# Will this change to a Trainium2 kernel pass its check?

The kernel runs 3 model parts in a row (glmedge, zamba, falcon3) on the 8 cores of one Trainium2 chip. It is written with Tile and Bass and kept as a source tree under src/, which a build step joins into one file. The check builds it, runs it in the instruction-level simulator with the race detector on, and compares the outputs with a reference. The source before the change passes.

## The change

~~~diff
--- a/src/common/outputs.py
+++ b/src/common/outputs.py
@@ -20,7 +20,7 @@
 def store(k):
     for i in range(2):
         for b in range(3):
-            k.sp.dma_start(out=k.outs[i][b * 128:(b + 1) * 128, :], in_=k.stage[i][b][:, :])
+            k.sp.dma_start(out=k.outs[i][b * 128:(b + 1) * 128, :], in_=k.stage[i][b][:, :], max_dma_last_dim=512)
     k.sp.dma_start(out=k.outs[2][:, :], in_=k.t.yo[:])
 def done(k):
     s = k.s
--- a/src/glmedge/ffn.py
+++ b/src/glmedge/ffn.py
@@ -6,8 +6,8 @@
 def _x(k, c, b):
     return exchange.place(k, exchange.X1, b)[:, c // 2, c % 2 * 128:c % 2 * 128 + 128]
 def statistics(k, b):
+    k.act.preload_act_table_set(norm.TABLE)
     k.act.wait_ge(k.s.recv[exchange.X1][b], 16)
-    k.act.preload_act_table_set(norm.TABLE)
     norm.gathered(k, 3 + b, exchange.sums(k, exchange.X1, b), 2048, k.t.eps6)
 def spread(k, b):
     k.pe.wait_ge(k.s.own_act, 2)
--- a/src/glmedge/loads.py
+++ b/src/glmedge/loads.py
@@ -15,7 +15,7 @@
     out = [_rows(k, plan.WO, "w_o", slice(0, 256))]
     for i in range(3):
         cols = slice(i * 256, i * 256 + 256)
-        out += [_rows(k, plan.WGU + 2 * i, "w_gate", cols, after if i == 2 else None), _rows(k, plan.WGU + 2 * i + 1, "w_up", cols)]
+        out += [_rows(k, plan.WGU + 2 * i, "w_gate", cols, after if i == 1 else None), _rows(k, plan.WGU + 2 * i + 1, "w_up", cols)]
     of = _w(k, "w_down").rearrange("(j p) c -> p j c", p=128)
     for i in range(3):
         to = stream.view(k, plan.WD[i], 2, 2048)
--- a/src/schedule.py
+++ b/src/schedule.py
@@ -17,7 +17,7 @@
     vectors.angles(k)
     stream.emit(k, loads.first(k))
     vectors.load(k)
-    stream.emit(k, loads.rest(k) + zloads.early(k) + zloads.gate(k) + floads.keys(k) + zloads.last(k) + floads.loads(k) + floads.last(k))
+    stream.emit(k, loads.rest(k) + zloads.early(k) + zloads.gate(k) + floads.keys(k) + floads.loads(k) + floads.last(k))
     k.act.preload_act_table_set(norm.TABLE)
     consts.emit(k)
     prep.gain(k)
--- a/src/zamba/loads.py
+++ b/src/zamba/loads.py
@@ -13,13 +13,11 @@
     to = stream.view(k, plan.PG, 16, 128)
     out = [(plan.PG, (s.oproj_pe, 3), [(to[:, :, 64 * i:64 * i + 64], u[:, :, bass.ds(pair * 64 + c, 64)]) for i, c in enumerate((4096, 4352))])]
     out += _halves(k, plan.V, u[:, :, bass.ds(k.pid * 512, 512)], ((s.qkv_pe, 3), (s.ffn_pe, 3)))
+    of = k.ins["zamba_w_o"].rearrange("(j p) c -> p j c", p=128)
+    for i, slot in enumerate(plan.O):
+        to = stream.view(k, slot, 2, 2048)
+        out.append((slot, (s.ffn_pe, (7, 11)[i]), [(to[:, j], of[:, 2 * i + j]) for j in range(2)]))
     return out
 def gate(k):
     return _halves(k, plan.Z, k.ins["zamba_w_z"].rearrange("(k p) c -> p k c", p=128), ((k.s.recv[exchange.X2][2], 16), None))
-def last(k):
-    of, out = k.ins["zamba_w_o"].rearrange("(j p) c -> p j c", p=128), []
-    for i, slot in enumerate(plan.O):
-        to = stream.view(k, slot, 2, 2048)
-        out.append((slot, None, [(to[:, j], of[:, 2 * i + j]) for j in range(2)]))
-    return out
 
--- a/src/zamba/oproj.py
+++ b/src/zamba/oproj.py
@@ -20,8 +20,8 @@
     exchange.send(k, exchange.ZPART, b, t.m_part[:, (3 + b) % 2], s.part_sent[(3 + b) % 2])
 def add(k, b):
     t, s, cols, ps = k.t, k.s, slice(b * 128, (b + 1) * 128), k.bank[5]
+    k.act.preload_act_table_set(norm.TABLE)
     k.act.wait_ge(s.recv[exchange.ZPART][b], 16)
-    k.act.preload_act_table_set(norm.TABLE)
     norm.gathered(k, 9 + b, exchange.sums(k, exchange.ZPART, b), 4096, t.eps5)
     k.pe.wait_ge(s.recv[exchange.ZPART][b], 16)
     k.pe.wait_ge(s.ss_dve, 7 + b)
--- a/src/zamba/project.py
+++ b/src/zamba/project.py
@@ -22,8 +22,8 @@
         w = stream.view(k, plan.PG, 16, 128)
         matmul.run(k, k.bank[2 + b % 2][:, 0:128], [(w[:, c, :], _x(k, c, b)) for c in range(16)]).then_inc(s.zp_pe, 1)
 def statistics(k, b):
+    k.act.preload_act_table_set(norm.TABLE)
     k.act.wait_ge(k.s.recv[exchange.X2][b], 16)
-    k.act.preload_act_table_set(norm.TABLE)
     norm.gathered(k, 6 + b, exchange.sums(k, exchange.X2, b), 2048, k.t.eps5)
 def spread(k, b):
     if b > 0:
~~~

## Review

The diff moves the zamba_w_o loads from their place between floads.keys and floads.loads into early and gives them waits on s.ffn_pe at 7 and 11. This search asks where ffn_pe and the stream slots are defined, incremented and waited on over the whole of src/.

~~~text
$ grep -rnE 'ffn_pe|stream\.|plan\.(O|WGU|WD|WO)\b' src
src/schedule.py:18:    stream.emit(k, loads.first(k))
src/schedule.py:20:    stream.emit(k, loads.rest(k) + zloads.early(k) + zloads.gate(k) + floads.keys(k) + zloads.last(k) + floads.loads(k) + floads.last(k))
src/common/arena.py:13:KEYS = WEIGHTS + stream.LATE * stream.SLOT_BYTES
src/common/arena.py:21:    for plan in (consts.PLAN, vectors.PLAN, norm.PLAN, exchange.PLAN, stream.PLAN, outputs.PLAN, glmedge.PLAN, zamba.PLAN, falcon3.PLAN):
src/common/sems.py:9:    ffn_pe ffn_dve ffn_act down_pe down_dve down_act add_pe x2_dve x2_act
src/common/sems.py:22:    s.full = ring("full", stream.SLOTS)
src/zamba/project.py:5:    return stream.view(k, slots[c // 8], 8, 512)[:, c % 8, cols]
src/zamba/project.py:22:        w = stream.view(k, plan.PG, 16, 128)
src/zamba/loads.py:7:        to = stream.view(k, slot, 8, 512)
src/zamba/loads.py:13:    to = stream.view(k, plan.PG, 16, 128)
src/zamba/loads.py:15:    out += _halves(k, plan.V, u[:, :, bass.ds(k.pid * 512, 512)], ((s.qkv_pe, 3), (s.ffn_pe, 3)))
src/zamba/loads.py:21:    for i, slot in enumerate(plan.O):
src/zamba/loads.py:22:        to = stream.view(k, slot, 2, 2048)
src/zamba/oproj.py:7:        for slot in plan.O:
src/zamba/oproj.py:11:    weights = lambda j: stream.view(k, plan.O[j // 2], 2, 2048)[:, j % 2, :]
src/glmedge/down.py:8:            k.pe.wait_ge(s.full[plan.WD[i]], plan.FULL_WD[i])
src/glmedge/down.py:10:    weights = lambda j: stream.view(k, plan.WD[j // 2], 2, 2048)[:, j % 2, :]
src/glmedge/ffn.py:18:        k.pe.wait_ge(s.full[plan.WGU], 32)
src/glmedge/ffn.py:19:        k.pe.wait_ge(s.full[plan.WGU + 1], 32)
src/glmedge/ffn.py:23:        w = stream.view(k, plan.WGU + up, 16, 256)
src/glmedge/ffn.py:27:    last.then_inc(s.ffn_pe, 1)
src/glmedge/ffn.py:38:            k.pe.wait_ge(s.full[plan.WGU + j + up], 32)
src/glmedge/ffn.py:39:        w, ps = stream.view(k, plan.WGU + j // 2 * 2 + up, 16, 256)[:, :, j % 2 * 128:j % 2 * 128 + 128], k.bank[BANKS[j][up]]
src/glmedge/ffn.py:42:        last.then_inc(s.ffn_pe, 1)
src/glmedge/ffn.py:54:    k.dve.wait_ge(s.ffn_pe, b + 1)
src/glmedge/ffn.py:62:        k.dve.wait_ge(s.ffn_pe, 2 * j + up)
src/glmedge/loads.py:6:    to, of = stream.view(k, slot, 16, 256), _w(k, name).rearrange("(k p) c -> p k c", p=128)
src/glmedge/loads.py:9:    to = stream.view(k, plan.WKV, 2, 16, 128)
src/glmedge/loads.py:11:    to, of = stream.view(k, plan.WQ, 16, 256), _w(k, "w_q").rearrange("(p k) c -> p k c", k=16)
src/glmedge/loads.py:15:    out = [_rows(k, plan.WO, "w_o", slice(0, 256))]
src/glmedge/loads.py:18:        out += [_rows(k, plan.WGU + 2 * i, "w_gate", cols, after if i == 2 else None), _rows(k, plan.WGU + 2 * i + 1, "w_up", cols)]
src/glmedge/loads.py:21:        to = stream.view(k, plan.WD[i], 2, 2048)
src/glmedge/loads.py:22:        out.append((plan.WD[i], (k.s.qkv_pe, 3), [(to[:, j], of[:, 2 * i + j]) for j in range(2)]))
src/glmedge/qkv.py:6:    kv, q = stream.view(k, plan.WKV, 2, 16, 128), stream.view(k, plan.WQ, 16, 256)
src/glmedge/oproj.py:9:    s, w = k.s, stream.view(k, plan.WO, 16, 256)
src/glmedge/oproj.py:11:        k.pe.wait_ge(s.full[plan.WO], 32)
src/falcon3/loads.py:7:        to = stream.view(k, slot, 8, 512)
src/falcon3/loads.py:16:        to = stream.view(k, slot, 8, 512)
src/falcon3/loads.py:19:        to = stream.view(k, slot, 16, 256)
src/falcon3/loads.py:24:    for i, slot in enumerate(plan.O):
(47 lines in all)
~~~

The search showed ffn_pe incremented at src/glmedge/ffn.py:27 and 42 and waited on at src/glmedge/ffn.py:54 and 62, with zamba/loads.py:15 also using it; it did not define the slots. This read asks in what order the ffn_pe increments come and what weights each one follows.

~~~text
$ cat -n src/glmedge/ffn.py | sed -n '1,75p'
1	from src.common import exchange, matmul, norm, stream
2	from src.common.types import AF, OP
3	from src.glmedge import plan
4	BLOCK_BANKS = (4, 6, 7)
5	BANKS = {2: (0, 1), 3: (2, 3), 4: (4, 6), 5: (0, 1)}
6	def _x(k, c, b):
7	    return exchange.place(k, exchange.X1, b)[:, c // 2, c % 2 * 128:c % 2 * 128 + 128]
8	def statistics(k, b):
9	    k.act.wait_ge(k.s.recv[exchange.X1][b], 16)
10	    k.act.preload_act_table_set(norm.TABLE)
11	    norm.gathered(k, 3 + b, exchange.sums(k, exchange.X1, b), 2048, k.t.eps6)
12	def spread(k, b):
13	    k.pe.wait_ge(k.s.own_act, 2)
14	    norm.spread(k, 3 + b, 5, 3 * b + 9)
15	def project_block(k, b):
16	    s = k.s
17	    if b == 0:
18	        k.pe.wait_ge(s.full[plan.WGU], 32)
19	        k.pe.wait_ge(s.full[plan.WGU + 1], 32)
20	        k.pe.wait_ge(s.att_act, 6)
21	    k.pe.wait_ge(s.recv[exchange.X1][b], 16)
22	    for up in range(2):
23	        w = stream.view(k, plan.WGU + up, 16, 256)
24	        for j in range(2):
25	            pairs = [(w[:, c, j * 128:(j + 1) * 128], _x(k, c, b)) for c in range(16)]
26	            last = matmul.run(k, k.bank[BLOCK_BANKS[b]][:, (2 * up + j) * 128:(2 * up + j + 1) * 128], pairs)
27	    last.then_inc(s.ffn_pe, 1)
28	def project(k, j):
29	    s = k.s
30	    if j == 2:
31	        k.pe.wait_ge(s.att_mix, 3)
32	    elif j == 3:
33	        k.pe.wait_ge(s.ss_dve, 3)
34	    else:
35	        k.pe.wait_ge(s.ffn_dve, {4: 5, 5: 11}[j])
36	    for up in range(2):
37	        if j % 2 == 0:
38	            k.pe.wait_ge(s.full[plan.WGU + j + up], 32)
39	        w, ps = stream.view(k, plan.WGU + j // 2 * 2 + up, 16, 256)[:, :, j % 2 * 128:j % 2 * 128 + 128], k.bank[BANKS[j][up]]
40	        for b in range(3):
41	            last = matmul.run(k, ps[:, b * 128:(b + 1) * 128], [(w[:, c, :], _x(k, c, b)) for c in range(16)])
42	        last.then_inc(s.ffn_pe, 1)
43	def _finish(k, step, silu, gs, us, out):
44	    k.act.wait_ge(k.s.ffn_dve, 3 * step + 1)
45	    k.act.activation(silu, gs, AF.Silu).then_inc(k.s.ffn_act, 1)
46	    k.dve.wait_ge(k.s.ffn_act, step + 1)
47	    k.dve.wait_ge(k.s.ffn_dve, 3 * step + 2)
48	    k.dve.tensor_tensor(out=out, in0=silu, in1=us, op=OP.mult).then_inc(k.s.ffn_dve, 1)
49	def activate_block(k, b):
50	    t, s, i, ps = k.t, k.s, b % 2, k.bank[BLOCK_BANKS[b]]
51	    pair = lambda a: a.rearrange("p (j t) -> p j t", j=2)
52	    bc = t.bc[:, 3 + b, :].unsqueeze(1).to_broadcast([128, 2, 128])
53	    k.dve.wait_ge(s.bc_act, 4 + b)
54	    k.dve.wait_ge(s.ffn_pe, b + 1)
55	    for up, to in ((0, t.gs), (1, t.us)):
56	        k.dve.tensor_tensor(out=pair(to[:, i, 0:256]), in0=pair(ps[:, up * 256:up * 256 + 256]), in1=bc, op=OP.mult).then_inc(s.ffn_dve, 1)
57	    _finish(k, b, pair(t.silu[:, i, 0:256]), pair(t.gs[:, i, 0:256]), pair(t.us[:, i, 0:256]), t.hid[:, 0:2, b * 128:(b + 1) * 128])
58	def activate(k, j):
59	    t, s, i, step = k.t, k.s, (j + 1) % 2, j + 1
60	    rows = t.bc[:, 3:6, :].rearrange("p b t -> p (b t)")
61	    for up, to in ((0, t.gs), (1, t.us)):
62	        k.dve.wait_ge(s.ffn_pe, 2 * j + up)
63	        k.dve.tensor_tensor(out=to[:, i], in0=k.bank[BANKS[j][up]][:, 0:384], in1=rows, op=OP.mult).then_inc(s.ffn_dve, 1)
64	    _finish(k, step, t.silu[:, i], t.gs[:, i], t.us[:, i], t.hid[:, j, :])
~~~

The search pointed to slot names in plan files and to stream.view and stream.emit without showing their definitions; s.full is a ring of stream.SLOTS (src/common/sems.py:22). This listing of assignments asks which slot number each plan name holds and what the stream constants are.

~~~text
$ grep -rnE '^[A-Z][A-Z0-9_, ]* = ' src
src/main.py:2:ALL = ("core_a", "core_b", "hbm")
src/main.py:3:QUAD = ("core_a", "core_b")
src/schedule.py:12:FRONT, REAR = (0, 1), (2, 3)
src/common/norm.py:2:TABLE = "natural_log_exp_and_others"
src/common/norm.py:3:PLAN = [
src/common/outputs.py:2:PLAN = [("nat", "state", 12288, [128, 3, 256], BF16)]
src/common/arena.py:7:FIRST, END = 16512, 229344
src/common/arena.py:8:CONST = FIRST
src/common/arena.py:9:STATE = CONST + 7168
src/common/arena.py:10:MESSAGE = STATE + 14080
src/common/arena.py:11:GATHER = MESSAGE + 17536
src/common/arena.py:12:WEIGHTS = GATHER + exchange.BYTES
src/common/arena.py:13:KEYS = WEIGHTS + stream.LATE * stream.SLOT_BYTES
src/common/arena.py:14:SCRATCH = KEYS + 18720
src/common/arena.py:15:REGIONS = {
src/common/stream.py:3:SLOTS, SLOT_BYTES, LATE = 12, 8192, 11
src/common/stream.py:4:PLAN = [
src/common/consts.py:2:PLAN = [
src/common/consts.py:8:IDENT, PERM, TRI, MASKS, PICK, QM = 10, 12, 3, 5, 9, 10
src/common/util.py:5:F32, BF16 = mybir.dt.float32, mybir.dt.bfloat16
src/common/util.py:6:OP, AF, AX = mybir.AluOpType, mybir.ActivationFunctionType, mybir.AxisListType
src/common/util.py:7:GROUPS = [list(range(8))]
src/common/vectors.py:3:PLAN = [
src/common/vectors.py:8:GM, ZA, GO, FA, COS, SIN, TAPS = 0, 2, 4, 8, 10, 11, 12
src/common/vectors.py:9:SMALL = 16 * 17
src/common/exchange.py:2:MIX, X1, PART, X2, ZPART = range(5)
src/common/exchange.py:3:KIND = ("mix", "x1", "part", "x2", "zpart")
src/common/exchange.py:4:TO_EACH = (False, False, True, False, True)
src/common/exchange.py:5:WIDTH = (256, 258, 258, 258, 258)
src/common/exchange.py:6:BYTES = 3 * 3 * 8 * 258 * 2
src/common/exchange.py:7:SPARE = 12384
src/common/exchange.py:8:CREDITS = 2
src/common/exchange.py:9:PLAN = [
src/common/sems.py:3:NAMES = """
src/common/types.py:2:F32, BF16, I32 = mybir.dt.float32, mybir.dt.bfloat16, mybir.dt.int32
src/common/types.py:3:OP, AF, AX = mybir.AluOpType, mybir.ActivationFunctionType, mybir.AxisListType
src/common/types.py:4:GROUPS = [list(range(8))]
src/common/types.py:5:T = 384
src/build.py:13:SRC = Path(__file__).resolve().parent
src/build.py:14:NAME = (SRC / "NAME").read_text().strip()
(59 lines in all)
~~~

The search named stream.view and stream.emit, and src/common/arena.py:21 lists stream among the common plans, so the file is likely src/common/stream.py. This read asks how emit turns the second field of a load into a wait and on which engine.

~~~text
$ cat -n src/common/stream.py | sed -n '1,40p'
1	from src.common import exchange
2	from src.common.types import BF16
3	SLOTS, SLOT_BYTES, LATE = 12, 8192, 11
4	PLAN = [
5	    ("weights", "weights", 0, [128, LATE, SLOT_BYTES // 2], BF16),
6	    ("late", "gather", exchange.SPARE, [128, SLOT_BYTES // 2], BF16),
7	]
8	def view(k, slot, *dims):
9	    flat = k.t.weights[:, slot, :] if slot < LATE else k.t.late[:]
10	    n = 1
11	    for d in dims:
12	        n *= d
13	    names = " ".join(f"d{j}" for j in range(len(dims)))
14	    return flat[:, 0:n].rearrange(f"p ({names}) -> p {names}", **{f"d{j}": d for j, d in enumerate(dims)})
15	def emit(k, loads):
16	    for slot, free, parts in loads:
17	        if free is not None:
18	            k.sp.wait_ge(*free)
19	        assert len(parts) == 2
20	        for out, source in parts:
21	            k.sp.dma_start(out=out, in_=source).then_inc(k.s.full[slot], 16)
~~~

emit at src/common/stream.py:15-21 puts each wait and each DMA on k.sp in list order, so a wait early in the list holds everything behind it; the plan files were not fully shown. This search asks which slot numbers and full count the zamba plan gives its weights.

~~~text
$ grep -rnE '^(W|FULL|O|V|Z|PG|G|D|K|Q|U)[A-Z0-9_, ]* = |^[A-Z].* = .*[0-9]' src/zamba/plan.py
17:PG, V, Z, O = 2, (1, 3), (4, 5), (6, 7)
18:FULL = 64
~~~

ffn_pe rises once in each of three project_block runs and twice in each project run, at src/glmedge/ffn.py:27 and 42. The glmedge plan was only named so far; this read asks which slots WGU, WD, WO, WQ and WKV take.

~~~text
$ cat -n src/glmedge/plan.py | sed -n '1,40p'
1	from src.common.types import BF16, F32
2	SCALE = 0.088388348
3	PLAN = [
4	    ("x", "gather", 12384, [128, 3, 2048], BF16), ("xg", "gather", 24768, [128, 16, 384], BF16),
5	    ("xT", "state", 0, [128, 2, 384], BF16), ("xTg", "state", 1536, [128, 2, 384], F32), ("x1", "state", 4608, [128, 2, 384], F32),
6	    ("x2", "state", 7680, [128, 2, 384], BF16), ("hid", "message", 12928, [128, 6, 384], BF16),
7	    ("p", "keys", 0, [128, 6, 384], BF16), ("pT", "keys", 4608, [128, 2, 3, 384], BF16), ("junk", "keys", 9216, [128, 2048], BF16),
8	    ("cosd", "keys", 13312, [128, 3, 128], BF16), ("sind", "keys", 14080, [128, 3, 128], BF16), ("stat", "keys", 14848, [128, 4, 6], F32),
9	    ("cosT", "scratch", 0, [128, 384], F32), ("sinT", "scratch", 1536, [128, 384], F32), ("raw", "scratch", 3072, [128, 2, 3, 128], BF16),
10	    ("ra", "scratch", 5632, [128, 3, 128], F32), ("rb", "scratch", 7168, [128, 3, 128], F32), ("rot", "scratch", 8704, [128, 3, 384], BF16),
11	    ("v", "scratch", 11008, [128, 3, 128], BF16),
12	    ("gs", "scratch", 0, [128, 2, 384], F32), ("us", "scratch", 3072, [128, 2, 384], F32), ("silu", "scratch", 6144, [128, 2, 384], F32),
13	    ("sq", "scratch", 11776, [128, 2, 2, 128], BF16),
14	]
15	WKV, WQ, WO, WGU, WD = 0, 1, 2, 3, (9, 10, 0)
16	FULL_WD = (32, 32, 64)
~~~

The schedule fixes what stands on the SP queue and the order of the PE phases, and the earlier lines showed only lines 12, 18 and 20 of it. This read asks where project_block stands relative to the stream.

~~~text
$ cat -n src/schedule.py | sed -n '1,80p'
1	from src.common import consts, norm, outputs, stream, vectors
2	from src.common.kernel import Kernel
3	from src.glmedge import attention, down, ffn, loads, oproj, prep, qkv
4	from src.falcon3 import attend, final, keys, tokens
5	from src.falcon3 import loads as floads
6	from src.falcon3 import oproj as foproj
7	from src.falcon3 import qkv as fqkv
8	from src.zamba import conv, dt, gate, link, project, scan
9	from src.zamba import loads as zloads
10	from src.zamba import oproj as zoproj
11	from src.zamba import prep as zprep
12	FRONT, REAR = (0, 1), (2, 3)
13	def start(k):
14	    vectors.gain(k)
15	    for b in range(3):
16	        prep.fetch(k, b)
17	    vectors.angles(k)
18	    stream.emit(k, loads.first(k))
19	    vectors.load(k)
20	    stream.emit(k, loads.rest(k) + zloads.early(k) + zloads.gate(k) + floads.keys(k) + zloads.last(k) + floads.loads(k) + floads.last(k))
21	    k.act.preload_act_table_set(norm.TABLE)
22	    consts.emit(k)
23	    prep.gain(k)
24	def glmedge(k):
25	    prep.warm(k, 24)
26	    for b in range(3):
27	        prep.transpose(k, b)
28	        prep.statistics(k, b)
29	    prep.double(k)
30	    prep.turn_tables(k)
31	    norm.spread(k, 0, 5, 6, 3)
32	    prep.scale_tables(k)
33	    prep.warm(k, 40)
34	    qkv.project(k, 0, 0)
35	    qkv.project(k, 0, 1)
36	    qkv.values(k, 0)
37	    qkv.project(k, 1, 0)
38	    qkv.rotate(k, 0)
39	    qkv.project(k, 1, 1)
40	    qkv.values(k, 1)
41	    attention.scores(k, 0)
42	    attention.exponents(k, 0)
43	    attention.divide(k, 0)
44	    prep.own(k)
45	    qkv.project(k, 2, 0)
46	    qkv.rotate(k, 1)
47	    attention.transpose(k, 0)
48	    qkv.project(k, 2, 1)
49	    attention.scores(k, 1)
50	    attention.mix(k, 0)
51	    attention.exponents(k, 1)
52	    qkv.rotate(k, 2)
53	    qkv.values(k, 2)
54	    attention.divide(k, 1)
55	    attention.scores(k, 2)
56	    attention.transpose(k, 1)
57	    attention.mix(k, 1)
58	    attention.exponents(k, 2)
59	    attention.divide(k, 2)
60	    oproj.project(k, 0)
61	    attention.transpose(k, 2)
62	    attention.mix(k, 2)
63	    oproj.residual(k, 0)
64	    oproj.project(k, 1)
65	    oproj.residual(k, 1)
66	    oproj.hand_over(k, 0)
67	    oproj.project(k, 2)
68	    oproj.residual(k, 2)
69	    oproj.hand_over(k, 1)
70	    oproj.hand_over(k, 2)
71	    oproj.tell(k)
72	    ffn.statistics(k, 0)
73	    ffn.project_block(k, 0)
74	    ffn.spread(k, 0)
75	    ffn.activate_block(k, 0)
76	    for b in (1, 2):
77	        ffn.statistics(k, b)
78	        ffn.project_block(k, b)
79	        ffn.spread(k, b)
80	        ffn.activate_block(k, b)
~~~

The diff changes the wait of one w_gate load from i equal to 2 to i equal to 1, and the value of after was not shown. This read asks what after is and which slots the loads in glmedge fill in what order.

~~~text
$ cat -n src/glmedge/loads.py | sed -n '1,30p'
1	from src.common import exchange, stream
2	from src.glmedge import plan
3	def _w(k, name):
4	    return k.ins["glmedge_" + name]
5	def _rows(k, slot, name, cols, free=None):
6	    to, of = stream.view(k, slot, 16, 256), _w(k, name).rearrange("(k p) c -> p k c", p=128)
7	    return slot, free, [(to[:, a:a + 8, :], of[:, a:a + 8, cols]) for a in (0, 8)]
8	def first(k):
9	    to = stream.view(k, plan.WKV, 2, 16, 128)
10	    kv = (plan.WKV, None, [(to[:, i], _w(k, n).rearrange("(p k) c -> p k c", k=16)) for i, n in enumerate(("w_k", "w_v"))])
11	    to, of = stream.view(k, plan.WQ, 16, 256), _w(k, "w_q").rearrange("(p k) c -> p k c", k=16)
12	    return [kv, (plan.WQ, None, [(to[:, a:a + 8, :], of[:, a:a + 8, :]) for a in (0, 8)])]
13	def rest(k):
14	    after = k.s.recv[exchange.X1][1], 16
15	    out = [_rows(k, plan.WO, "w_o", slice(0, 256))]
16	    for i in range(3):
17	        cols = slice(i * 256, i * 256 + 256)
18	        out += [_rows(k, plan.WGU + 2 * i, "w_gate", cols, after if i == 2 else None), _rows(k, plan.WGU + 2 * i + 1, "w_up", cols)]
19	    of = _w(k, "w_down").rearrange("(j p) c -> p j c", p=128)
20	    for i in range(3):
21	        to = stream.view(k, plan.WD[i], 2, 2048)
22	        out.append((plan.WD[i], (k.s.qkv_pe, 3), [(to[:, j], of[:, 2 * i + j]) for j in range(2)]))
23	    return out
~~~

In src/glmedge/plan.py:15 WGU starts at 3 and src/zamba/plan.py:17 puts O at slots 6 and 7, so O overwrites w_up of cols pair 1 and w_gate of pair 2. Does any tile or other full user touch slots 6 and 7?

~~~text
$ grep -rnE '"(weights|late)"|\.full\b|falcon3.*(ffn_pe|plan\.)|^ *[A-Z_, ]+ = .*\(\(?[0-9]|"stage|k\.stage|\.stage|max_dma|outs\b|ffn_pe.*\(|^[QKOVG][A-Z, ]* = ' src
src/main.py:3:QUAD = ("core_a", "core_b")
src/main.py:15:def tile_stack_glmedge_zamba_falcon3_kernel(tc, ins, outs):
src/main.py:16:    schedule.run(tc, ins, outs)
src/schedule.py:12:FRONT, REAR = (0, 1), (2, 3)
src/schedule.py:196:def run(tc, ins, outs):
src/schedule.py:197:    k = Kernel(tc, ins, outs)
src/schedule.py:198:    k.stage = outputs.staging(k)
src/common/outputs.py:16:    k.pool.remote_dma_broadcast_einops(k.stage[i][b][:, :].bitcast(I32), k.t.nat[:, b, :].bitcast(I32), remote_sem=k.s.y_here[3 * i + b], local_sem=k.s.y_sent, repeat="R p c -> S p (R c)")
src/common/outputs.py:23:            k.sp.dma_start(out=k.outs[i][b * 128:(b + 1) * 128, :], in_=k.stage[i][b][:, :])
src/common/outputs.py:24:    k.sp.dma_start(out=k.outs[2][:, :], in_=k.t.yo[:])
src/common/outputs.py:27:    out = {(s.y_done[3 * i + b], 1): [k.stage[i][b][:, :]] for i in range(2) for b in range(3)}
src/common/arena.py:11:GATHER = MESSAGE + 17536
src/common/arena.py:13:KEYS = WEIGHTS + stream.LATE * stream.SLOT_BYTES
src/common/arena.py:17:    "weights": (WEIGHTS, KEYS), "keys": (KEYS, SCRATCH), "scratch": (SCRATCH, END),
src/common/stream.py:5:    ("weights", "weights", 0, [128, LATE, SLOT_BYTES // 2], BF16),
src/common/stream.py:6:    ("late", "gather", exchange.SPARE, [128, SLOT_BYTES // 2], BF16),
src/common/stream.py:21:            k.sp.dma_start(out=out, in_=source).then_inc(k.s.full[slot], 16)
src/common/util.py:6:OP, AF, AX = mybir.AluOpType, mybir.ActivationFunctionType, mybir.AxisListType
src/common/util.py:7:GROUPS = [list(range(8))]
src/common/util.py:9:    def __init__(self, tc, ins, outs):
src/common/util.py:10:        self.tc, self.nc, self.ins, self.outs = tc, tc.nc, ins, outs
src/common/vectors.py:8:GM, ZA, GO, FA, COS, SIN, TAPS = 0, 2, 4, 8, 10, 11, 12
src/common/exchange.py:3:KIND = ("mix", "x1", "part", "x2", "zpart")
src/common/exchange.py:5:WIDTH = (256, 258, 258, 258, 258)
src/common/sems.py:22:    s.full = ring("full", stream.SLOTS)
src/common/types.py:3:OP, AF, AX = mybir.AluOpType, mybir.ActivationFunctionType, mybir.AxisListType
src/common/types.py:4:GROUPS = [list(range(8))]
src/common/kernel.py:3:    def __init__(self, tc, ins, outs):
src/common/kernel.py:4:        self.tc, self.nc, self.ins, self.outs = tc, tc.nc, ins, outs
src/zamba/layer.py:148:        env.store_natural(pool, x3, env.outs[1], "y1")
src/zamba/project.py:13:                k.pe.wait_ge(s.full[slot], plan.FULL)
src/zamba/project.py:44:                k.pe.wait_ge(s.full[slot], plan.FULL)
src/zamba/plan.py:17:PG, V, Z, O = 2, (1, 3), (4, 5), (6, 7)
src/zamba/oproj.py:8:            k.pe.wait_ge(s.full[slot], plan.FULL)
src/glmedge/down.py:8:            k.pe.wait_ge(s.full[plan.WD[i]], plan.FULL_WD[i])
src/glmedge/layer.py:152:        env.store_natural(pool, x2, env.outs[0], "y0")
src/glmedge/plan.py:15:WKV, WQ, WO, WGU, WD = 0, 1, 2, 3, (9, 10, 0)
src/glmedge/plan.py:16:FULL_WD = (32, 32, 64)
src/glmedge/ffn.py:4:BLOCK_BANKS = (4, 6, 7)
src/glmedge/ffn.py:5:BANKS = {2: (0, 1), 3: (2, 3), 4: (4, 6), 5: (0, 1)}
(62 lines in all)
~~~

The lines show weights and late as the tiles of PLAN in src/common/stream.py; the lines of falcon3, with its tiles and full users, fell past the cut, so other tiles on the weights region stay open. This read, from floads.keys at src/schedule.py:20, asks which waits the Falcon loads use once zloads.last is gone.

~~~text
$ cat -n src/falcon3/loads.py | sed -n '1,40p'
1	from src.common import stream
2	from src.falcon3 import plan
3	def _cache(k, slots, name, free):
4	    out = []
5	    for i, slot in enumerate(slots):
6	        of = k.ins["falcon3_" + name][8 * i:8 * i + 8].rearrange("b o (s two) e -> s (b o) (two e)", two=2)
7	        to = stream.view(k, slot, 8, 512)
8	        out.append((slot, free[i], [(to[:, a:a + 4, :], of[:, a:a + 4, :]) for a in (0, 4)]))
9	    return out
10	def keys(k):
11	    return _cache(k, plan.K, "k_past", (None, (k.s.down_pe, 12)))
12	def loads(k):
13	    s, w = k.s, lambda name: k.ins["falcon3_" + name].rearrange("(k p) c -> p k c", p=128)
14	    out, used = [], (s.zp_pe, 3)
15	    for i, slot in enumerate(plan.Q):
16	        to = stream.view(k, slot, 8, 512)
17	        out.append((slot, None, [(to[:, a:a + 4, :], w("w_q")[:, 8 * i + a:8 * i + a + 4, :]) for a in (0, 4)]))
18	    for slot, name, free in ((plan.WK, "w_k", None), (plan.WV, "w_v", used)):
19	        to = stream.view(k, slot, 16, 256)
20	        out.append((slot, free, [(to[:, a:a + 8, :], w(name)[:, a:a + 8, :]) for a in (0, 8)]))
21	    return out + _cache(k, plan.V, "v_past", (None, None))
22	def last(k):
23	    out, w = [], k.ins["falcon3_w_o"].rearrange("(k p) c -> p k c", p=128)
24	    for i, slot in enumerate(plan.O):
25	        to = stream.view(k, slot, 2, 2048)
26	        out.append((slot, ((k.s.kt_pe, 16), (k.s.x3_here, 16))[i], [(to[:, a], w[:, 2 * i + a, :]) for a in (0, 1)]))
27	    return out
~~~

src/common/outputs.py:23 moves stage[i][b] to outs with a plain DMA, to which the diff adds max_dma_last_dim=512, a name src/ does not define. This search asks what the library does with that argument.

~~~text
$ grep -rnE max_dma_last_dim lib/concourse
(library or docs, not printed)
~~~

The library search pointed to bass_core_rust.pyi line 749, where the argument has a default constant, and to stubs in two other files. The Falcon loads carry waits of their own or none, in unchanged order. This read asks in which unit the limit counts and when it is refused.

~~~text
$ cat -n lib/concourse/bass_core_rust.pyi | sed -n '728,790p'
(library or docs, not printed)
~~~

Line 749 showed that the limit is an integer argument of balance_dma_aps with a default, but neither its unit nor its refusals, so that point stays open. The position of ffn.project for j in 2 to 5 after src/schedule.py:80 was not read either.

## Verdict

1. Zamba O now loads slots 6 and 7 (zamba/plan.py:17) after ffn_pe 7 and 11, instead of behind the X2 wait of gate. With WGU = 3, slot 6 is w_up for j 2 and 3, slot 7 w_gate for j 4 and 5. ffn.py:27 gives 3 increments, line 42 two per j: 3 + 2 + 2 = 7 ends j 3, 3 + 8 = 11 ends j 5. Both loads follow the last reads if j ascends, which the waits 2*j+up at ffn.py:62 fit; the emitting lines were not read, a small open point.
2. full[6] and full[7]: PE waits for 32 at ffn.py:38 before those increments of ffn_pe, so the new increments cannot meet those waits. The O readers wait for FULL = 64.
3. SP queue: loads.rest, with the glmedge weights WO, WGU and WD, stands ahead of the new waits, so FFN and down do not need anything behind them.
4. The X1[1] wait moves to slot 5. Slots 3 and 4 stand ahead, and project_block reads only those. The later slots keep this wait by queue order. WD also comes later, likely costing time only.
5. Falcon loads keep their own waits, and the removed loads had none, so order after gate holds.
6. The table preloads swap with a wait on the same engine; likely harmless.
7. max_dma_last_dim=512 likely only splits the rows of the copy; its unit and limits stay open, and this risk weighs most.

Forecast: passes.

## The check

~~~text
tile_stack_glmedge_zamba_falcon3.py: 40 modules, 1526 lines
Relative error of output 0 in the simulator: 4.443e-03
Relative error of output 1 in the simulator: 6.683e-03
Relative error of output 2 in the simulator: 7.691e-03
1 passed
~~~

## What the pass rests on

The check passed, which does not show why. The order of ffn.project over j was left unread, and the counts 7 and 11 for slots 6 and 7 rest on it. This search asks in which order the schedule emits the project, activate and down phases.

~~~text
$ grep -rnE 'ffn\.|down\.|for [bj] in' src/schedule.py
15:    for b in range(3):
26:    for b in range(3):
72:    ffn.statistics(k, 0)
73:    ffn.project_block(k, 0)
74:    ffn.spread(k, 0)
75:    ffn.activate_block(k, 0)
76:    for b in (1, 2):
77:        ffn.statistics(k, b)
78:        ffn.project_block(k, b)
79:        ffn.spread(k, b)
80:        ffn.activate_block(k, b)
81:    for j in range(2, 6):
82:        ffn.project(k, j)
83:        ffn.activate(k, j)
85:    down.project(k, 0, FRONT + REAR)
86:    down.project(k, 1, FRONT + REAR)
87:    down.add(k, 0)
88:    down.project(k, 2, FRONT)
89:    down.hand_over(k, 0)
90:    down.project(k, 2, REAR)
91:    down.add(k, 1)
95:    down.hand_over(k, 1)
98:    down.add(k, 2)
99:    down.tell(k)
104:    down.hand_over(k, 2)
105:    for b in range(2):
106:        down.store(k, b)
119:    down.store(k, 2)
148:    for b in range(3):
193:    for b in range(2):
~~~

The schedule emits project and activate for j from 2 to 5 in ascending order at src/schedule.py:81-83, which settles the counts: ffn_pe is 5 after j 2, 7 after j 3, 9 after j 4 and 11 after j 5. Does the check fail when each O load waits for one j less?

The waits on ffn_pe at 7 and 11 hold the two zamba_w_o loads until the last PE reads of w_up in slot 6 (j 3) and w_gate in slot 7 (j 5). With 5 and 9 the loads still follow the waits on full at j 2 and j 4, so no count is confused, but nothing orders the writes of the DMA with the matmuls of j 3 and j 5. The race detector should report a data race between such a DMA write and a PE read of the weights tile.

~~~diff
--- a/src/zamba/loads.py
+++ b/src/zamba/loads.py
@@ -16,7 +16,7 @@
     of = k.ins["zamba_w_o"].rearrange("(j p) c -> p j c", p=128)
     for i, slot in enumerate(plan.O):
         to = stream.view(k, slot, 2, 2048)
-        out.append((slot, (s.ffn_pe, (7, 11)[i]), [(to[:, j], of[:, 2 * i + j]) for j in range(2)]))
+        out.append((slot, (s.ffn_pe, (5, 9)[i]), [(to[:, j], of[:, 2 * i + j]) for j in range(2)]))
     return out
 def gate(k):
     return _halves(k, plan.Z, k.ins["zamba_w_z"].rearrange("(k p) c -> p k c", p=128), ((k.s.recv[exchange.X2][2], 16), None))
~~~

A data race: the race detector should stop the run with a RaceCondition on the weights tile, between a zamba_w_o DMA write to slot 6 or 7 and a PE matmul read of ffn.project at src/glmedge/ffn.py:41.

~~~text
tile_stack_glmedge_zamba_falcon3.py: 40 modules, 1526 lines
E   concourse.bass_interp.WorkerRaceCondition: Worker process crashed during simulation: 1 (exit code 1), 2 (exit code 1), 3 (exit code 1), 4 (exit code 1), 5 (exit code 1), 6 (exit code 1), 7 (exit code 1), 8 (exit code 1)
E   Worker 1 raised bass_rust.RaceCondition: Single-core race (core 0)
E   WRITE(timed_kernel/weights_133) without proper synchronization with prior op READ(timed_kernel/weights_133) which is PE instruction #833, but this WRITE is only synchronized with PE instructions through #752. The current op is SDMA packets on HWDGE queue of SP (qSPDynamicHW) engines 0,1,2,3,4,5,6,7,8,9,10,11,12,13,14,15 (#53 on engine 0).
E   Prior Instruction I-1547 :  PE Matmult out=[dt.float32@psum_set+1792:[[4096, 128], [1, 128]]] in=[dt.bfloat16@timed_kernel/g_x1_127_set+4128:[[6192, 128], [1, 128]], dt.bfloat16@timed_kernel/weights_133_set+24704:[[45056, 128], [1, 128]]] start_tensor_calc=True stop_tensor_calc=False tile_size=(128, 128) tile_position=(0, 0)  layer=timed_kernel
E   Current Instruction I-274 :  SP DMACopy wait:S[ffn_pe]>=5 out=[dt.bfloat16@timed_kernel/weights_133_set+24576:[[45056, 128], [1, 2048]]] in=[dt.bfloat16@zamba_w_o_set:[[2048, 128], [1, 2048]]] queue=qSPDynamicHW mode=Copy oob_is_err=True cce_op=AluOpType.bypass single_packet=False ant_dge_precooked=True  update:S[full6]+=16 layer=timed_kernel
E   Prior READ AP: PhysicalAccessPattern(ap=[[45056, 128], [1, 128]], offset=24704, dtype=dt.bfloat16, dynamic_ap_info=None, memref='timed_kernel/weights_133', memsetref='timed_kernel/weights_133_set', shape_register=None, bass_ap=None)
E   Current WRITE AP: PhysicalAccessPattern(ap=[[45056, 128], [1, 2048]], offset=24576, dtype=dt.bfloat16, dynamic_ap_info=None, memref='timed_kernel/weights_133', memsetref='timed_kernel/weights_133_set', shape_register=None, bass_ap=None)
E   Shadow view of prior READ:811
E   Shadow view of current WRITE:902
E   Prior Instruction Traceback:
E     File "test_sim_stack_glmedge_zamba_falcon3.py", line 1161, in test_tile_stack_glmedge_zamba_falcon3
E       _rtest()
E     File "test_sim_stack_glmedge_zamba_falcon3.py", line 867, in test_tile_stack_glmedge_zamba_falcon3
E       _ret = tile_stack_glmedge_zamba_falcon3_kernel(tc, ins, outs)
E     File "src/main.py:16, in tile_stack_glmedge_zamba_falcon3_kernel
E       schedule__run(tc, ins, outs)
E     File "src/schedule.py:202, in schedule__run
E       schedule__glmedge(k)
E     File "src/schedule.py:82, in schedule__glmedge
E       glmedge_ffn__project(k, j)
E     File "src/glmedge/ffn.py:41, in glmedge_ffn__project
E       last = common_matmul__run(k, ps[:, b * 128:(b + 1) * 128], [(w[:, c, :], glmedge_ffn___x(k, c, b)) for c in range(16)])
E     File "src/common/matmul.py:4, in common_matmul__run
E       ins = k.pe.matmul(out, lhsT, rhs, start=first and i == 0, stop=last and i == len(pairs) - 1)
E   Current Instruction Traceback:
E     File "test_sim_stack_glmedge_zamba_falcon3.py", line 1161, in test_tile_stack_glmedge_zamba_falcon3
E       _rtest()
E     File "test_sim_stack_glmedge_zamba_falcon3.py", line 867, in test_tile_stack_glmedge_zamba_falcon3
E       _ret = tile_stack_glmedge_zamba_falcon3_kernel(tc, ins, outs)
E     File "src/main.py:16, in tile_stack_glmedge_zamba_falcon3_kernel
E       schedule__run(tc, ins, outs)
E     File "src/schedule.py:201, in schedule__run
E       schedule__start(k)
E     File "src/schedule.py:20, in schedule__start
E       common_stream__emit(k, glmedge_loads__rest(k) + zamba_loads__early(k) + zamba_loads__gate(k) + falcon3_loads__keys(k) + falcon3_loads__loads(k) + falcon3_loads__last(k))
E     File "src/common/stream.py:21, in common_stream__emit
E       k.sp.dma_start(out=out, in_=source).then_inc(k.s.full[slot], 16)
E   caused by RuntimeError: in instruction I-274: OpDebugInfo(OpDebugInfoData { op_name: None, tensorizer_id: None, filename: Some("tile_stack_glmedge_zamba_falcon3.py"), lineno: Some(164), bass_funcname: Some("common_stream__emit"), kernel_name: Some("test_tile_stack_glmedge_zamba_falcon3:timed_kernel"), 
E   (The other workers' errors are in this exception's `raised`, and on stderr.)
1 failed
~~~

## Why

The changed kernel passes, as forecast. In src/zamba/loads.py the zamba_w_o loads into slots 6 and 7 of the weights tile wait on the SP queue for ffn_pe at 7 and 11. src/glmedge/ffn.py:27 adds three increments and line 42 two for each j, ascending from 2 to 5 (src/schedule.py:81-83): 7 ends j 3, the last glmedge reader of slot 6, and 11 ends j 5, the last one of slot 7. With 5 and 9 the run raised RaceCondition between the slot 6 DMA write, waiting for 5, and a PE Matmult read from ffn.py:41. Both counts changed together, so slot 7 is not isolated; the other edits were not tested apart. In these runs, zamba_w_o loads ordered after the last glmedge reads of their slots passed, and releasing them one j earlier raced at slot 6.

Read before the verdict: src/glmedge/ffn.py:1-75, src/common/stream.py:1-40, src/glmedge/plan.py:1-40, src/schedule.py:1-80, src/glmedge/loads.py:1-30, src/falcon3/loads.py:1-40, lib/concourse/bass_core_rust.pyi:728-790.
